# Will this change to a Trainium2 kernel pass its check?

The kernel runs 3 model parts in a row (siglip, confl, internlm) on the 8 cores of one Trainium2 chip. It is written with Tile and Bass and kept as a source tree under src/, which a build step joins into one file. The check builds it, runs it in the instruction-level simulator with the race detector on, and compares the outputs with a reference. The source before the change passes.

## The change

~~~diff
--- a/src/common/attention.py
+++ b/src/common/attention.py
@@ -52,7 +52,7 @@
 def out(nc, a, s, n, i, mix, bias, dh, rows):
     nc.vector.wait_ge(s.at_v, n + i + 1)
     nc.vector.tensor_scalar(mix(i % 2, i // 4), region(a, i, dh, rows), bias(i % 2), None, ALU.add).then_inc(s.at_x, 1)
-def run(nc, a, s, n, q, k, v, mix, bias, dh, rows, idle, ahead):
+def run(nc, a, s, n, q, k, v, mix, bias, dh, rows, idle, between):
     score(nc, a, s, n, 0, q, k)
     peak(nc, a, s, n, 0)
     power(nc, a, s, n, 0)
@@ -69,10 +69,10 @@
                 peak(nc, a, s, n, i + 2)
             turn(nc, a, s, n, i)
             keep(nc, a, s, n, i)
-        if i == COMBOS:
-            ahead()
         if i:
             weigh(nc, a, s, n, i - 1, v, dh, rows)
             if (i - 1) % 4 > 1:
                 out(nc, a, s, n, i - 1, mix, bias, dh, rows)
+        for step in between.get(i, ()):
+            step()
 
--- a/src/common/mlp.py
+++ b/src/common/mlp.py
@@ -18,12 +18,13 @@
         hooks.get(m, lambda: None)()
 def pieces(D):
     return [(u, lo, min(512, D - lo)) for u in range(2) for lo in range(0, D, 512)]
-def down(nc, a, s, h, n, D, lhs, sizes, w, ready, loaded, both, hooks, later=None):
+def steps(nc, a, s, h, n, D, lhs, sizes, w, ready, loaded, both, later=None):
     t, part, count = nc.tensor, a[f"part{h}"], len(pieces(D)) // 2
-    t.wait_ge(*loaded)
-    t.wait_ge(s.dn_act, n[1])
-    t.wait_ge(s.dn_dve, n[2])
-    for q, (u, lo, cols) in enumerate(pieces(D)):
+    def step(q, u, lo, cols):
+        if q == 0:
+            t.wait_ge(*loaded)
+            t.wait_ge(s.dn_act, n[1])
+            t.wait_ge(s.dn_dve, n[2])
         ps, dve = a.f32(2 + q % 2, cols), both and q % 2
         if q > 1:
             t.wait_ge(*((s.dn_dve, n[2] + q // 2) if dve else (s.dn_act, n[1] + (q // 2 if both else q - 1))))
@@ -36,12 +37,15 @@
         eng.wait_ge(s.dn_pe, n[0] + q + 1)
         out = part[:, u, lo : lo + cols]
         (eng.tensor_copy(out, ps) if dve else eng.copy(out, ps)).then_inc(s.dn_dve if dve else s.dn_act, 1)
+        if q % count == count - 1:
+            copies = n[1] + (q // 2 if both else q) + 1, n[2] + ((q + 1) // 2 if both else 0)
+            send = lambda: scatter(nc, a, s, h, u, D, copies)
+            send() if later is None else later.append(send)
+    return [lambda q=q, p=p: step(q, *p) for q, p in enumerate(pieces(D))]
+def down(todo, hooks):
+    for q, step in enumerate(todo):
+        step()
         hooks.get(q, lambda: None)()
-        if q % count == count - 1:
-            u and hooks.get("last", lambda: None)()
-            copies = n[1] + (q // 2 if both else q) + 1, n[2] + ((q + 1) // 2 if both else 0)
-            send = lambda u=u, copies=copies: scatter(nc, a, s, h, u, D, copies)
-            send() if later is None else later.append(send)
 def scatter(nc, a, s, h, u, D, copies):
     nc.gpsimd.wait_ge(s.dn_act, copies[0])
     nc.gpsimd.wait_ge(s.dn_dve, copies[1])
--- a/src/common/vectors.py
+++ b/src/common/vectors.py
@@ -42,8 +42,9 @@
         t.wait_ge(*load)
     for j in range(0, n, per):
         ps, k = a.f32(banks[j // per]), min(per, n - j)
-        if j // per > 1 or (j and banks[0] == banks[1]):
-            t.wait_ge(act[0], act[1] + j // per - (banks[0] != banks[1]))
+        before = [i for i in range(j // per) if banks[i] == banks[j // per]]
+        if before:
+            t.wait_ge(act[0], act[1] + before[-1] + 1)
         for i in range(k):
             x = t.matmul(ps[:, i * W : i * W + W], a["selg"][:, :], rows[:, j + i, :], start=True, stop=True, skip_group_check=True)
         x.then_inc(pe[0], 1)
--- a/src/confl/attn.py
+++ b/src/confl/attn.py
@@ -1,7 +1,7 @@
 from src.common import attention, mlp
-from src.confl import plan
+from src.confl import chain, plan
 from src.confl.config import D, DH
-def run(nc, a, s, stream, n, outs, pieces):
+def run(nc, a, s, stream, n, outs, pieces, k0):
     nc.tensor.wait_ge(s.rot_dve, 8)
     nc.tensor.wait_ge(s.rot_act, 4)
     rows = lambda hd: slice(64 * hd, 64 * hd + 64)
@@ -9,10 +9,12 @@
     k = lambda hd: a["kT"][:, 0, :]
     v = lambda c, hd: a["V"][:, c, hd * DH : hd * DH + DH]
     mix = lambda hd, h: a["mixT"][rows(hd), 0, h * 256 : h * 256 + 256]
-    out = lambda h: project(nc, a, s, stream, h, outs, tuple(x + h * y for x, y in zip(pieces, (4, 2, 2))))
-    attention.run(nc, a, s, n, q, k, v, mix, lambda hd: 0.0, DH, 64, 5, lambda: out(0))
-    out(1)
-def project(nc, a, s, stream, h, outs, pieces):
+    out = lambda h, both: project(nc, a, s, stream, h, outs, tuple(x + h * y for x, y in zip(pieces, (4, 2, 2))), both)
+    half0 = out(0, True)
+    attention.run(nc, a, s, n, q, k, v, mix, lambda hd: 0.0, DH, 64, 5, {5: half0[0:2], 6: half0[2:4]})
+    chain.collect(nc, a, s, 0, k0, 1.0)
+    mlp.down(out(1, False), {})
+def project(nc, a, s, stream, h, outs, pieces, both):
     lhs = lambda m, u: a["mixT"][:, 0, h * 256 + u * 128 : h * 256 + u * 128 + 128]
-    mlp.down(nc, a, s, h, pieces, D, lhs, [128], a["cw_o"], [(s.at_x, outs + 2 * h + 2)], stream.at(plan.WO), True, {})
+    return mlp.steps(nc, a, s, h, pieces, D, lhs, [128], a["cw_o"], [(s.at_x, outs + 2 * h + 2)], stream.at(plan.WO), both)
 
--- a/src/confl/conv.py
+++ b/src/confl/conv.py
@@ -62,5 +62,5 @@
             nc.scalar.activation(a["mixT"][:, 0, h * 256 : h * 256 + 256], a.b16(5 + h, 256), ACT.Silu, bias=vec("b_dw"), scale=vec("g_dw")).then_inc(s.cv_act, 1)
 def project(nc, a, s, stream, h, pieces, hooks):
     lhs = lambda m, u: a["mixT"][:, 0, h * 256 + u * 128 : h * 256 + u * 128 + 128]
-    mlp.down(nc, a, s, h, pieces, D, lhs, [128], a["cw_pw2"], [(s.cv_act, h + 1)], stream.at(plan.PW2), True, hooks)
+    mlp.down(mlp.steps(nc, a, s, h, pieces, D, lhs, [128], a["cw_pw2"], [(s.cv_act, h + 1)], stream.at(plan.PW2), True), hooks)
 
--- a/src/confl/ff.py
+++ b/src/confl/ff.py
@@ -8,5 +8,5 @@
 def down(nc, a, s, stream, h, f, n, pieces, load, hooks, later=None):
     lhs = lambda m, u: a[f"hid{h}"][:, m, u * 128 : u * 128 + 128]
     ready = [(s.up_act, n + m + 1) for m in range(len(FF))]
-    mlp.down(nc, a, s, h, pieces, D, lhs, FF, a[f"cw_{f}down"], ready, stream.at(load), False, hooks, later=later)
+    mlp.down(mlp.steps(nc, a, s, h, pieces, D, lhs, FF, a[f"cw_{f}down"], ready, stream.at(load), False, later), hooks)
 
--- a/src/confl/plan.py
+++ b/src/confl/plan.py
@@ -1,6 +1,7 @@
 from concourse import bass
 from src.confl.config import TAPS
-(F1UP, F1DOWN, WQ, WK, WV, WO, COS, SIN, B_F1, B_O, PW1U, PW1G, PW2, B_PW2, F2UP, F2DOWN, B_F2, NORMS) = range(15, 33)
+(F1UP, F1DOWN, WQ, WK, WV, WO, COS, SIN, B_F1, B_O, PW1U, PW1G, PW2, B_PW2, B_F2, NORMS) = range(15, 31)
+F2UP, F2DOWN = 51, 52
 ROW = {"b_f1down": (B_F1, 4), "b_o": (B_O, 5), "b_pw2": (B_PW2, 6), "b_f2down": (B_F2, 7)}
 NORM = ("f1", "a", "c", "f2", "out")
 def vectors(vec, row, ins, pid):
@@ -31,10 +32,11 @@
         put(PW1U + i, a["cw_pw1"][:, i, :, :], rows(g("w_pw1"), 8)[:, :, bass.ds(pid * 128 + 1024 * i, 128)])
     put(PW2, a["cw_pw2"][:, :, :], rows(g("w_pw2"), 1))
     row("b_pw2")
-    put(F2UP, a["cw_f2up"][:, :, :], rows(g("w_f2up"), 8))
-    put(F2DOWN, a["cw_f2down"][:, :, :], rows(g("w_f2down"), 4))
     row("b_f2down")
     for i, n in enumerate(NORM):
         for j in range(2):
             put(NORMS + 2 * i + j, a["rowL"][:, 2 * i + j, :], g(("g_", "b_")[j] + n).rearrange("(g w) -> g w", g=4))
+def load_last(nc, a, stream, ins):
+    stream.load(nc.sync, F2UP, a["cw_f2up"][:, :, :], rows(ins["confl_w_f2up"], 8))
+    stream.load(nc.sync, F2DOWN, a["cw_f2down"][:, :, :], rows(ins["confl_w_f2down"], 4))
 
--- a/src/internlm/plan.py
+++ b/src/internlm/plan.py
@@ -1,8 +1,8 @@
-FIRST = 42
-KEY = (*range(FIRST, FIRST + 6), FIRST + 7, FIRST + 15)
-VALS = (FIRST + 6, FIRST + 8, FIRST + 16, FIRST + 17)
-W = FIRST + 9
-WO = FIRST + 18
+FIRST = 40
+KEY = (*range(FIRST, FIRST + 6), FIRST + 7, FIRST + 8)
+VALS = (FIRST + 6, FIRST + 9, FIRST + 10, FIRST + 19)
+W = FIRST + 13
+WO = FIRST + 20
 KB, KQ, VB = 16, 8, 32
 def vectors(vec, row, ins):
     for t in range(2):
@@ -16,15 +16,12 @@
 def values(nc, a, stream, ins, c):
     src = ins["internlm_v_past"].rearrange("b k s e -> s (b k) e")
     stream.load(nc.sync, VALS[c], a[f"v{c}"][:, :, :], src[:, VB * c : VB * c + VB, :])
-def weights(nc, a, stream, ins):
-    lo, i = 0, W
-    for n in ("w_q", "w_k", "w_v"):
-        w = ins[f"internlm_{n}"]
+def weights(nc, a, stream, ins, which):
+    for i in which:
+        w, lo = ins[f"internlm_w_{'qkv'[i]}"], (0, 256, 384)[i]
         for t in range(2):
             out = a["iw_qkv"][:, 8 * t : 8 * t + 8, lo : lo + w.shape[1]]
-            stream.load(nc.sync, i, out, w[1024 * t : 1024 * t + 1024, :].rearrange("(p c) n -> p c n", c=8))
-            i += 1
-        lo += w.shape[1]
+            stream.load(nc.sync, W + 2 * i + t, out, w[1024 * t : 1024 * t + 1024, :].rearrange("(p c) n -> p c n", c=8))
 def last(nc, a, stream, ins):
     stream.load(nc.sync, WO, a["iw_o"][:, :, :], ins["internlm_w_o"].rearrange("(g p) n -> p g n", p=128))
 
--- a/src/prologue.py
+++ b/src/prologue.py
@@ -37,20 +37,22 @@
     wait(s.sct[1][1], 2)
     iplan.values(nc, a, stream, ins, 0)
     wait(s.sct[0][1], 3)
-    iplan.keys(nc, a, stream, ins, range(6, 7))
+    iplan.keys(nc, a, stream, ins, range(6, 8))
     wait(s.sct[1][1], 3)
     iplan.values(nc, a, stream, ins, 1)
     wait(s.gat[1], 3)
-    iplan.weights(nc, a, stream, ins)
-    iplan.keys(nc, a, stream, ins, range(7, 8))
+    iplan.values(nc, a, stream, ins, 2)
+    cplan.load_last(nc, a, stream, ins)
     wait(s.gat[1], 4)
-    iplan.values(nc, a, stream, ins, 2)
+    iplan.weights(nc, a, stream, ins, range(1))
+    wait(s.conv, 1)
+    iplan.weights(nc, a, stream, ins, range(1, 3))
     wait(s.sct[1][1], 6)
     iplan.values(nc, a, stream, ins, 3)
     iplan.last(nc, a, stream, ins)
 def columns(nc, a, s, vt, vc):
-    vectors.columns(nc, a, vt, a["rowT"], a.f32(4, vt.w), (s.vec_in3, 16 * len(vt.loads)), s.vec_pe)
-    vectors.keep(nc, a.f32(4, vt.w), a["taps"][:, :], (s.vec_pe, 3), s.vec_dve)
+    vectors.columns(nc, a, vt, a["rowT"], a.f32(0, vt.w), (s.vec_in3, 16 * len(vt.loads)), s.vec_pe)
+    vectors.keep(nc, a.f32(0, vt.w), a["taps"][:, :], (s.vec_pe, 3), s.vec_dve)
     vectors.keep(nc, a["colC"][:, 0 : vc.w], a["vecC"][:, 0 : vc.w], (s.vec_in2, 16 * len(vc.loads)), s.vec_dve)
     for eng in (nc.scalar, nc.vector):
         eng.wait_ge(s.vec_dve, 3)
--- a/src/schedule.py
+++ b/src/schedule.py
@@ -31,17 +31,17 @@
     start.run(nc, a, s, stream, S("b_q"), finish)
     sattn.run(nc, a, s, stream)
     table(nc, a, ACT.Gelu_apprx_tanh, 0)
-    schain.collect(nc, a, s, 0)
     schain.settle(nc, a, s, 0)
     own.launch(nc, a, s, 0, 0, 288)
-    nc.tensor.wait_ge(s.at_x, 4)
+    prologue.columns(nc, a, s, vt, vc)
     tables.norms(nc, a, s, stream)
+    schain.collect(nc, a, s, 1)
+    schain.settle(nc, a, s, 1)
+    own.launch(nc, a, s, 1, 0, 288)
     nc.vector.wait_ge(s.tab_act, 11)
     nc.tensor.wait_ge(s.tab_act, 11)
-    prologue.columns(nc, a, s, vt, vc)
-    schain.collect(nc, a, s, 1)
     up_bias = a["vecS"][:, vs.col["b_up"] : vs.col["b_up"] + 4], S("b_up_t")
-    sff.up(nc, a, s, stream, 0, up_bias, {0: lambda: schain.settle(nc, a, s, 1), 1: lambda: own.launch(nc, a, s, 1, 0, 288)})
+    sff.up(nc, a, s, stream, 0, up_bias, {})
     tables.expand(nc, a, s, stream, a["taps"])
     cqkv.clear(nc, a, s)
     sff.down(nc, a, s, stream, 0, {})
@@ -50,32 +50,33 @@
     table(nc, a, ACT.Silu, 1)
     tables.turn(nc, a, s)
     up1 = lambda h, hooks: ff.up(nc, a, s, stream, h, "f1", 10 + 4 * h, 2, C("b_f1up"), cplan.F1UP, hooks)
-    down1 = lambda h, hooks: ff.down(nc, a, s, stream, h, "f1", 10 + 4 * h, (24 + 4 * h, 18 + 4 * h, 6), cplan.F1DOWN, hooks)
+    down1 = lambda h, hooks: ff.down(nc, a, s, stream, h, "f1", 10 + 4 * h, (24 + 4 * h, 21 + 4 * h, 3), cplan.F1DOWN, hooks)
     up1(0, {2: lambda: take(1), 3: lambda: go(1, 1, 0)})
     down1(0, {0: lambda: out(1, 1)})
     nc.tensor.wait_ge(s.tab_dve, 3)
     key(0)
     up1(1, {1: lambda: got(0, 2, 0.5), 2: lambda: go(0, 2, 1), 3: lambda: own.launch(nc, a, s, 0, 2, 256, False)})
     down1(1, {})
-    cqkv.project(nc, a, s, stream, 0, 3, (26, 6), C1, {1: lambda: got(1, 2, 0.5), 2: lambda: go(1, 2, 1)})
+    cqkv.project(nc, a, s, stream, 0, 3, (29, 3), C1, {1: lambda: got(1, 2, 0.5), 2: lambda: go(1, 2, 1)})
     out(1, 2)
     cqkv.rotate(nc, a, s, 0)
-    cqkv.project(nc, a, s, stream, 1, 3, (26, 6), C1)
+    cqkv.project(nc, a, s, stream, 1, 3, (29, 3), C1)
     table(nc, a, ACT.Exp, 2)
     cqkv.rotate(nc, a, s, 1)
     for h in range(2):
         outputs.send(nc, s, full[0], a[f"y0_{h}"][:, :], h, s.yout0)
-    attn.run(nc, a, s, stream, 8, 4, (32, 26, 6))
+    attn.run(nc, a, s, stream, 8, 4, (32, 29, 3), 3)
     table(nc, a, ACT.Sigmoid, 3)
-    for h in range(2):
-        got(h, 3, 1.0)
-        go(h, 3, 2)
-        out(h, 3)
+    go(0, 3, 2)
+    out(0, 3)
     key(1)
-    nc.tensor.wait_ge(s.dn_act, 30)
-    nc.tensor.wait_ge(s.dn_dve, 10)
+    got(1, 3, 1.0)
+    go(1, 3, 2)
+    out(1, 3)
+    key(2)
+    nc.tensor.wait_ge(s.dn_act, 35)
+    nc.tensor.wait_ge(s.dn_dve, 5)
     conv.glu(nc, a, s, stream, 0, 4, C1)
-    key(2)
     conv.glu(nc, a, s, stream, 1, 4, C1)
     table(nc, a, ACT.Silu, 4)
     nc.tensor.wait_ge(s.kt_act, 6)
@@ -86,7 +87,7 @@
     conv.norm(nc, a, s, C1)
     nc.tensor.wait_ge(s.kt_act, 10)
     for j, h in enumerate((1, 0)):
-        conv.project(nc, a, s, stream, h, (40 + 4 * j, 30 + 2 * j, 10 + 2 * j), {})
+        conv.project(nc, a, s, stream, h, (40 + 4 * j, 35 + 2 * j, 5 + 2 * j), {})
     nc.tensor.wait_ge(s.cv_dve, 4)
     for h in (1, 0):
         got(h, 4, 1.0)
@@ -94,7 +95,7 @@
         out(h, 4)
         key(6 - h)
     up2 = lambda j, h, hooks: ff.up(nc, a, s, stream, h, "f2", 18 + 4 * j, 5, C("b_f2up"), cplan.F2UP, hooks)
-    down2 = lambda j, h, hooks, later=None: ff.down(nc, a, s, stream, h, "f2", 18 + 4 * j, (48 + 4 * j, 34 + 4 * j, 14), cplan.F2DOWN, hooks, later)
+    down2 = lambda j, h, hooks, later=None: ff.down(nc, a, s, stream, h, "f2", 18 + 4 * j, (48 + 4 * j, 39 + 4 * j, 9), cplan.F2DOWN, hooks, later)
     for t in range(2):
         iqkv.fold(nc, a, s, stream, C(f"ilm_g{t}"), t)
     up2(0, 1, {})
--- a/src/siglip/attn.py
+++ b/src/siglip/attn.py
@@ -1,5 +1,5 @@
-from src.common import attention, exchange, mlp, own, vectors
-from src.siglip import plan
+from src.common import attention, exchange, mlp
+from src.siglip import chain, plan
 from src.siglip.config import D, DH
 def run(nc, a, s, stream):
     q = lambda hd, t: a["qT"][:, hd, t * 128 : t * 128 + 128]
@@ -10,21 +10,14 @@
     for sem in (s.qk_dve, s.qk_act, s.v_act, s.v_dve):
         nc.tensor.wait_ge(sem, 2)
     nc.gpsimd.wait_ge(s.v_pe, 4)
-    nc.gpsimd.wait_ge(s.res_pe, 2)
     exchange.credit(nc, s, s.free, *(a[n][:] for n in ("recv0", "recv1", "hall0", "hall1")))
     nc.gpsimd.wait_ge(s.free, exchange.ARRIVE)
-    nc.tensor.wait_ge(s.res_act, 2)
-    attention.run(nc, a, s, 0, q, k, v, mix, bias, DH, 0, 5, lambda: project(nc, a, s, stream, 0))
-    project(nc, a, s, stream, 1)
-    loaded = [stream.at(i) for i in (plan.BO, plan.BD, plan.GM, plan.BM)]
-    vectors.spread(nc, a, (4, 7, 4, 7), a["brow"][:, 0:4, :], a["normS"], loaded, (s.tab_pe, 0), (s.tab_act, 0))
-    nc.tensor.wait_ge(s.tab_act, 4)
-    nc.vector.wait_ge(s.res_act, 2)
-    nc.vector.wait_ge(s.tab_act, 4)
-    for h in range(2):
-        own.prepare(nc, a, h, a["normS"][:, 0, :])
-def project(nc, a, s, stream, h):
+    half0 = project(nc, a, s, stream, 0, True)
+    attention.run(nc, a, s, 0, q, k, v, mix, bias, DH, 0, 5, {5: half0[0:2], 6: half0[2:4], 7: half0[4:6]})
+    chain.collect(nc, a, s, 0)
+    mlp.down(project(nc, a, s, stream, 1, False), {})
+def project(nc, a, s, stream, h, both):
     lhs = lambda m, u: a["mixT"][:, m, h * 256 + u * 128 : h * 256 + u * 128 + 128]
     ready = [(s.at_x, 2 * h + 1), (s.at_x, 2 * h + 2)]
-    mlp.down(nc, a, s, h, (6 * h, 3 * h, 3 * h), D, lhs, [128, 128], a["sw_o"], ready, stream.at(plan.WO), True, {})
+    return mlp.steps(nc, a, s, h, (6 * h, 3 * h, 3 * h), D, lhs, [128, 128], a["sw_o"], ready, stream.at(plan.WO), both)
 
--- a/src/siglip/entry.py
+++ b/src/siglip/entry.py
@@ -1,5 +1,7 @@
 from concourse import bass, mybir
+from src.common import own, vectors
 from src.common.rsqrt import rsqrt
+from src.siglip import plan
 from src.siglip.config import EPS, K, W
 ALU = mybir.AluOpType
 CUT = 5
@@ -38,17 +40,25 @@
     nc.scalar.copy(out[:, 0:CUT, :], view(0, CUT)).then_inc(s.n1_act, 1)
     nc.vector.wait_ge(s.n1_pe, 2 * t + 2)
     nc.vector.tensor_copy(out[:, CUT:K, :], view(2, K - CUT)).then_inc(s.n1_evd, 1)
+def norms(nc, a, s, stream):
+    nc.tensor.wait_ge(s.n1_act, 4)
+    nc.tensor.wait_ge(s.n1_evd, 4)
+    loaded = [stream.at(i) for i in (plan.BO, plan.BD, plan.GM, plan.BM)]
+    vectors.spread(nc, a, range(4), a["brow"][:, 0:4, :], a["normS"], loaded, (s.tab_pe, 0), (s.tab_act, 0))
 def residual_load(nc, a, s, ins, pid):
     for t in range(4):
         nc.gpsimd.dma_start(out=a["x64"][16 * t : 16 * t + 16, :], in_=ins["siglip_x"][bass.ds(pid * 16 + 128 * t, 16), :]).then_inc(s.res_in, 16)
 def residual(nc, a, s):
     nc.tensor.wait_ge(s.res_in, 64)
-    nc.tensor.wait_ge(s.qk_act, 2)
+    nc.tensor.wait_ge(s.tab_act, 4)
     for h in range(2):
-        ps, r = a.f32(5 + h, W), slice(32 * h, 32 * h + 32)
+        ps, r = a.f32(h, W), slice(32 * h, 32 * h + 32)
         for g in range(4):
             i = nc.tensor.matmul(ps[32 * g : 32 * g + 32, :], a["ident"][r, r], a["x64"][r, W * g : W * g + W], start=True, stop=True, skip_group_check=True)
         i.then_inc(s.res_pe, 1)
         nc.scalar.wait_ge(s.res_pe, h + 1)
         nc.scalar.copy(a["xown"][:, h, 0:W], ps).then_inc(s.res_act, 1)
+    nc.vector.wait_ge(s.res_act, 2)
+    for h in range(2):
+        own.prepare(nc, a, h, a["normS"][:, 0, :])
 
--- a/src/siglip/ff.py
+++ b/src/siglip/ff.py
@@ -11,5 +11,5 @@
     lhs = lambda m, u: a[f"hid{h}"][0 : FF[m], m, u * 128 : u * 128 + 128]
     ready = [(s.up_act, 5 * h + m + 1) for m in range(5)]
     nc.tensor.wait_ge(*stream.at(plan.DOWN_T))
-    mlp.down(nc, a, s, h, (12 + 6 * h, 6 + 6 * h, 6), D, lhs, FF, a["sw_down"], ready, stream.at(plan.DOWN), False, hooks)
+    mlp.down(mlp.steps(nc, a, s, h, (12 + 6 * h, 9 + 6 * h, 3), D, lhs, FF, a["sw_down"], ready, stream.at(plan.DOWN), False), hooks)
 
--- a/src/siglip/qkv.py
+++ b/src/siglip/qkv.py
@@ -10,7 +10,7 @@
         x = nc.gpsimd.memset(a[n][64:128, :, :], 0.0)
     x.then_inc(s.zero, 1)
 def fold(nc, a, s, stream):
-    t, w, ps, bias = nc.tensor, a["sw_qkv"], a.f32(0, 6), a["biasA"]
+    t, w, ps, bias = nc.tensor, a["sw_qkv"], folded(a), a["biasA"]
     t.wait_ge(s.col_act, 1)
     for i in range(3):
         t.wait_ge(*stream.at(plan.WQ + i))
@@ -19,6 +19,8 @@
             for c in range(K):
                 x = t.matmul(out, w[:, i, c, hd * DH : hd * DH + DH], bias[:, c : c + 1], start=c == 0, stop=c == K - 1, skip_group_check=True)
     x.then_inc(s.fold_pe, 1)
+def folded(a):
+    return a.bank[3][:, 256:262]
 def scale(nc, a, s, stream, i):
     nc.vector.wait_ge(s.col_act, 1)
     nc.vector.wait_ge(*stream.at(plan.WQ + i))
@@ -32,7 +34,7 @@
     x.then_inc(s.fold_k, 1)
 def biases(nc, a, s, rows):
     nc.vector.wait_ge(s.fold_pe, 1)
-    nc.vector.tensor_tensor(a["qkvb"][0:DH, :], a.f32(0, 6)[0:DH, :], rows[0:DH, 0:6], ALU.add).then_inc(s.fold_dve, 1)
+    nc.vector.tensor_tensor(a["qkvb"][0:DH, :], folded(a)[0:DH, :], rows[0:DH, 0:6], ALU.add).then_inc(s.fold_dve, 1)
 def keys(nc, a, s, h):
     t, h1, w = nc.tensor, a["h1"], a["sg_qkv"]
     t.wait_ge(s.n1_act, 2 * h + 2)
@@ -62,6 +64,7 @@
     t, h1, w = nc.tensor, a["h1"], a["sg_qkv"]
     t.wait_ge(s.fold_w, 2)
     t.wait_ge(s.fold_dve, 1)
+    t.wait_ge(s.res_act, 2)
     for u in range(4):
         ps = a.f32(u, QKV)
         for c in range(K):
--- a/src/siglip/start.py
+++ b/src/siglip/start.py
@@ -12,12 +12,13 @@
         if pair == 0:
             qkv.scale_k(nc, a, s, stream)
             finish()
+            qkv.fold(nc, a, s, stream)
         else:
             qkv.scale(nc, a, s, stream, 2)
+            qkv.biases(nc, a, s, rows)
+            entry.norms(nc, a, s, stream)
         qkv.keys(nc, a, s, pair)
-    qkv.fold(nc, a, s, stream)
-    qkv.biases(nc, a, s, rows)
+    entry.residual(nc, a, s)
     qkv.keep(nc, a, s)
     qkv.values(nc, a, s)
-    entry.residual(nc, a, s)
 
~~~

## Review

The change spreads half 0's projection over earlier passes of the attention loop, moves the fold and residual of siglip, renumbers load slots and drops a wait in schedule.py. What order of phases does src/schedule.py set before the change, and which waits stand between them?

~~~text
$ cat -n src/schedule.py | sed -n '1,80p'
1	from concourse import mybir
2	from src import prologue
3	from src.common import outputs, own, plan, vectors
4	from src.common.arena import Arena
5	from src.common.sems import Sems
6	from src.common.stream import Stream
7	from src.common.warm import table, warm
8	from src.confl import attn, chain, conv, ff, tables
9	from src.confl import plan as cplan
10	from src.confl import qkv as cqkv
11	from src.internlm import keys, mix, scores, spread
12	from src.internlm import qkv as iqkv
13	from src.siglip import attn as sattn
14	from src.siglip import chain as schain
15	from src.siglip import ff as sff
16	from src.siglip import start
17	ACT = mybir.ActivationFunctionType
18	BF = mybir.dt.bfloat16
19	def blocks(nc, a, s, stream, vs, vc, vt, full):
20	    S, C = (lambda n: a["vecS"][:, vs.col[n] :]), (lambda n: a["vecC"][:, vc.col[n] :])
21	    C1 = lambda n: C(n)[:, 0:1]
22	    key = lambda c: keys.chunk(nc, a, s, stream, c, (4, 7))
23	    got = lambda h, k, factor: chain.collect(nc, a, s, h, k, factor)
24	    take = lambda h: chain.handover(nc, a, s, h, 1, 288)
25	    go = lambda h, k, n: chain.settle(nc, a, s, h, k, n)
26	    out = lambda h, k: own.launch(nc, a, s, h, k, 256)
27	    def finish():
28	        vectors.keep(nc, a.f32(7, vs.w), a["vecS"][:, 0 : vs.w], (s.vec_pe, 2), s.vec_dve)
29	        for eng in (nc.scalar, nc.vector, nc.tensor):
30	            eng.wait_ge(s.vec_dve, 1)
31	    start.run(nc, a, s, stream, S("b_q"), finish)
32	    sattn.run(nc, a, s, stream)
33	    table(nc, a, ACT.Gelu_apprx_tanh, 0)
34	    schain.collect(nc, a, s, 0)
35	    schain.settle(nc, a, s, 0)
36	    own.launch(nc, a, s, 0, 0, 288)
37	    nc.tensor.wait_ge(s.at_x, 4)
38	    tables.norms(nc, a, s, stream)
39	    nc.vector.wait_ge(s.tab_act, 11)
40	    nc.tensor.wait_ge(s.tab_act, 11)
41	    prologue.columns(nc, a, s, vt, vc)
42	    schain.collect(nc, a, s, 1)
43	    up_bias = a["vecS"][:, vs.col["b_up"] : vs.col["b_up"] + 4], S("b_up_t")
44	    sff.up(nc, a, s, stream, 0, up_bias, {0: lambda: schain.settle(nc, a, s, 1), 1: lambda: own.launch(nc, a, s, 1, 0, 288)})
45	    tables.expand(nc, a, s, stream, a["taps"])
46	    cqkv.clear(nc, a, s)
47	    sff.down(nc, a, s, stream, 0, {})
48	    sff.up(nc, a, s, stream, 1, up_bias, {3: lambda: take(0), 4: lambda: go(0, 1, 0)})
49	    sff.down(nc, a, s, stream, 1, {1: lambda: out(0, 1)})
50	    table(nc, a, ACT.Silu, 1)
51	    tables.turn(nc, a, s)
52	    up1 = lambda h, hooks: ff.up(nc, a, s, stream, h, "f1", 10 + 4 * h, 2, C("b_f1up"), cplan.F1UP, hooks)
53	    down1 = lambda h, hooks: ff.down(nc, a, s, stream, h, "f1", 10 + 4 * h, (24 + 4 * h, 18 + 4 * h, 6), cplan.F1DOWN, hooks)
54	    up1(0, {2: lambda: take(1), 3: lambda: go(1, 1, 0)})
55	    down1(0, {0: lambda: out(1, 1)})
56	    nc.tensor.wait_ge(s.tab_dve, 3)
57	    key(0)
58	    up1(1, {1: lambda: got(0, 2, 0.5), 2: lambda: go(0, 2, 1), 3: lambda: own.launch(nc, a, s, 0, 2, 256, False)})
59	    down1(1, {})
60	    cqkv.project(nc, a, s, stream, 0, 3, (26, 6), C1, {1: lambda: got(1, 2, 0.5), 2: lambda: go(1, 2, 1)})
61	    out(1, 2)
62	    cqkv.rotate(nc, a, s, 0)
63	    cqkv.project(nc, a, s, stream, 1, 3, (26, 6), C1)
64	    table(nc, a, ACT.Exp, 2)
65	    cqkv.rotate(nc, a, s, 1)
66	    for h in range(2):
67	        outputs.send(nc, s, full[0], a[f"y0_{h}"][:, :], h, s.yout0)
68	    attn.run(nc, a, s, stream, 8, 4, (32, 26, 6))
69	    table(nc, a, ACT.Sigmoid, 3)
70	    for h in range(2):
71	        got(h, 3, 1.0)
72	        go(h, 3, 2)
73	        out(h, 3)
74	    key(1)
75	    nc.tensor.wait_ge(s.dn_act, 30)
76	    nc.tensor.wait_ge(s.dn_dve, 10)
77	    conv.glu(nc, a, s, stream, 0, 4, C1)
78	    key(2)
79	    conv.glu(nc, a, s, stream, 1, 4, C1)
80	    table(nc, a, ACT.Silu, 4)
~~~

Which semaphores and banks does the attention loop use?

~~~text
$ cat -n src/common/attention.py | sed -n '1,80p'
1	from concourse import mybir
2	from src.common.warm import warm
3	ALU = mybir.AluOpType
4	ACT = mybir.ActivationFunctionType
5	AX = mybir.AxisListType
6	COMBOS = 8
7	PV = ((2, 3), (4, 7))
8	def score(nc, a, s, n, i, q, k):
9	    if n + i > 1:
10	        nc.tensor.wait_ge(s.at_e, n + i - 1)
11	    nc.tensor.matmul(a.f32(i % 2), q(i % 2, i // 2), k(i % 2), start=True, stop=True).then_inc(s.at_s, 1)
12	def peak(nc, a, s, n, i):
13	    nc.vector.wait_ge(s.at_s, n + i + 1)
14	    nc.vector.tensor_reduce(a["sm"][:, i % 4, 0:1], a.f32(i % 2), AX.X, ALU.max, negate=True).then_inc(s.at_m, 1)
15	def power(nc, a, s, n, i):
16	    sm = a["sm"][:, i % 4, :]
17	    nc.scalar.wait_ge(s.at_m, n + i + 1)
18	    if n + i > 2:
19	        nc.scalar.wait_ge(s.at_t, n + i - 2)
20	    nc.scalar.activation(a["P"][:, i % 3, :], a.f32(i % 2), ACT.Exp, bias=sm[:, 0:1], accum_out=sm[:, 1:2]).then_inc(s.at_e, 1)
21	def scale(nc, a, s, n, i):
22	    v, sm = nc.vector, a["sm"][:, i % 4, :]
23	    v.wait_ge(s.at_e, n + i + 1)
24	    v.reciprocal(sm[:, 2:3], sm[:, 1:2])
25	    v.drain()
26	    if n + i > 2:
27	        v.wait_ge(s.at_t, n + i - 2)
28	    v.tensor_scalar(a["inverse"][:, i % 3, :], a["ident"][:, :], sm[:, 2:3], None, ALU.mult).then_inc(s.at_p, 1)
29	def turn(nc, a, s, n, i):
30	    t, P, ps = nc.tensor, a["P"][:, i % 3, :], a.f32(5 + i % 2)
31	    t.wait_ge(s.at_p, n + i + 1)
32	    if n + i > 1:
33	        t.wait_ge(s.at_c, n + i - 1)
34	    for c in range(4):
35	        x = t.matmul(ps[:, c * 128 : c * 128 + 128], P[:, c * 128 : c * 128 + 128], a["inverse"][:, i % 3, :], start=True, stop=True, skip_group_check=True)
36	    x.then_inc(s.at_t, 1)
37	def keep(nc, a, s, n, i):
38	    nc.scalar.wait_ge(s.at_t, n + i + 1)
39	    if n + i > 1:
40	        nc.scalar.wait_ge(s.at_v, n + i - 1)
41	    nc.scalar.copy(a["PT"][:, i % 2, :], a.f32(5 + i % 2)).then_inc(s.at_c, 1)
42	def region(a, i, dh, rows):
43	    lo = rows * (i % 2)
44	    return a.bank[PV[i // 4][i % 2]][lo : lo + dh, 0:256]
45	def weigh(nc, a, s, n, i, v, dh, rows):
46	    nc.tensor.wait_ge(s.at_c, n + i + 1)
47	    c0 = (i // 2 % 2) * 128
48	    po = region(a, i, dh, rows)[:, c0 : c0 + 128]
49	    for c in range(4):
50	        x = nc.tensor.matmul(po, v(c, i % 2), a["PT"][:, i % 2, c * 128 : c * 128 + 128], start=c == 0, stop=c == 3, skip_group_check=True)
51	    x.then_inc(s.at_v, 1)
52	def out(nc, a, s, n, i, mix, bias, dh, rows):
53	    nc.vector.wait_ge(s.at_v, n + i + 1)
54	    nc.vector.tensor_scalar(mix(i % 2, i // 4), region(a, i, dh, rows), bias(i % 2), None, ALU.add).then_inc(s.at_x, 1)
55	def run(nc, a, s, n, q, k, v, mix, bias, dh, rows, idle, ahead):
56	    score(nc, a, s, n, 0, q, k)
57	    peak(nc, a, s, n, 0)
58	    power(nc, a, s, n, 0)
59	    score(nc, a, s, n, 1, q, k)
60	    peak(nc, a, s, n, 1)
61	    warm(nc, a, idle, PV[0][0])
62	    for i in range(COMBOS + 1):
63	        if i < COMBOS:
64	            if i + 1 < COMBOS:
65	                power(nc, a, s, n, i + 1)
66	            scale(nc, a, s, n, i)
67	            if i + 2 < COMBOS:
68	                score(nc, a, s, n, i + 2, q, k)
69	                peak(nc, a, s, n, i + 2)
70	            turn(nc, a, s, n, i)
71	            keep(nc, a, s, n, i)
72	        if i == COMBOS:
73	            ahead()
74	        if i:
75	            weigh(nc, a, s, n, i - 1, v, dh, rows)
76	            if (i - 1) % 4 > 1:
77	                out(nc, a, s, n, i - 1, mix, bias, dh, rows)
~~~

src/common/attention.py lines 7 to 77 place scores in banks 0 and 1, turns in 5 and 6, weighed values in 2, 3, then 4, 7. Which waits, banks and counts do down and scatter of src/common/mlp.py hold?

~~~text
$ cat -n src/common/mlp.py | sed -n '1,60p'
1	from concourse import mybir
2	from src.common import exchange, tokens
3	from src.common.exchange import ARRIVE
4	ACT = mybir.ActivationFunctionType
5	def up(nc, a, s, h, n, K, w, sizes, func, bias, arrived, loaded, hooks):
6	    t, hall, hid = nc.tensor, a[f"hall{h}"], a[f"hid{h}"]
7	    t.wait_ge(s.gat[h], ARRIVE * arrived)
8	    t.wait_ge(*loaded)
9	    for m, rows in enumerate(sizes):
10	        ps = a.f32((n + m) % 2, 256)
11	        if n + m > 1:
12	            t.wait_ge(s.up_act, n + m - 1)
13	        for c in range(K):
14	            i = t.matmul(ps[0:rows, :], w(c, m), tokens.half(hall, c), start=c == 0, stop=c == K - 1)
15	        i.then_inc(s.up_pe, 1)
16	        nc.scalar.wait_ge(s.up_pe, n + m + 1)
17	        nc.scalar.activation(hid[0:rows, m, :], ps[0:rows, :], func, bias=bias(m)[0:rows, 0:1]).then_inc(s.up_act, 1)
18	        hooks.get(m, lambda: None)()
19	def pieces(D):
20	    return [(u, lo, min(512, D - lo)) for u in range(2) for lo in range(0, D, 512)]
21	def down(nc, a, s, h, n, D, lhs, sizes, w, ready, loaded, both, hooks, later=None):
22	    t, part, count = nc.tensor, a[f"part{h}"], len(pieces(D)) // 2
23	    t.wait_ge(*loaded)
24	    t.wait_ge(s.dn_act, n[1])
25	    t.wait_ge(s.dn_dve, n[2])
26	    for q, (u, lo, cols) in enumerate(pieces(D)):
27	        ps, dve = a.f32(2 + q % 2, cols), both and q % 2
28	        if q > 1:
29	            t.wait_ge(*((s.dn_dve, n[2] + q // 2) if dve else (s.dn_act, n[1] + (q // 2 if both else q - 1))))
30	        for m, rows in enumerate(sizes):
31	            if q == 0 or (u == 1 and lo == 0):
32	                t.wait_ge(*ready[m] if q == 0 else ready[-1])
33	            i = t.matmul(ps, lhs(m, u), w[0:rows, m, lo : lo + cols], start=m == 0, stop=m == len(sizes) - 1)
34	        i.then_inc(s.dn_pe, 1)
35	        eng = nc.vector if dve else nc.scalar
36	        eng.wait_ge(s.dn_pe, n[0] + q + 1)
37	        out = part[:, u, lo : lo + cols]
38	        (eng.tensor_copy(out, ps) if dve else eng.copy(out, ps)).then_inc(s.dn_dve if dve else s.dn_act, 1)
39	        hooks.get(q, lambda: None)()
40	        if q % count == count - 1:
41	            u and hooks.get("last", lambda: None)()
42	            copies = n[1] + (q // 2 if both else q) + 1, n[2] + ((q + 1) // 2 if both else 0)
43	            send = lambda u=u, copies=copies: scatter(nc, a, s, h, u, D, copies)
44	            send() if later is None else later.append(send)
45	def scatter(nc, a, s, h, u, D, copies):
46	    nc.gpsimd.wait_ge(s.dn_act, copies[0])
47	    nc.gpsimd.wait_ge(s.dn_dve, copies[1])
48	    exchange.scatter(nc, s, a[f"recv{h}"][:, u : u + 1, 0:D], a[f"part{h}"][:, u : u + 1, 0:D], s.sct[h][u])
~~~

The change lets bank reuse in src/common/vectors.py follow a list of earlier banks. What do spread, columns and keep do, and on which counts do they wait?

~~~text
$ cat -n src/common/vectors.py | sed -n '1,75p'
1	class Vectors:
2	    def __init__(self):
3	        self.n, self.w, self.col, self.loads, self.cuts = 0, 0, {}, [], []
4	    def add(self, name, ap, k=1, blocks=1, starts=(0,)):
5	        n = ap.shape[0]
6	        self.col[name] = self.w
7	        self.loads.append((self.n, n, ap))
8	        for b in range(blocks):
9	            m = n // blocks
10	            for c in range(k):
11	                self.cuts += [(self.w, self.n + b * m + c, m // k, k, p) for p in starts]
12	                self.w += 1
13	        self.n += n
14	class Columns:
15	    def __init__(self):
16	        self.w, self.col, self.loads = 0, {}, []
17	    def add(self, name, ap, k=1):
18	        self.col[name] = self.w
19	        self.loads.append((self.w, k, ap))
20	        self.w += k
21	def load_columns(eng, vec, tile, sem):
22	    for lo, k, ap in vec.loads:
23	        eng.dma_start(out=tile[:, lo : lo + k], in_=ap.rearrange("(p k) -> p k", k=k)).then_inc(sem, 16)
24	def load(eng, vec, row, sem):
25	    for lo, n, ap in vec.loads:
26	        eng.dma_start(out=row[:, lo : lo + n], in_=ap.rearrange("(r n) -> r n", r=1)).then_inc(sem, 16)
27	def columns(nc, a, vec, row, ps, loaded, sem, part=slice(None)):
28	    t, one = nc.tensor, a["ident"][0:1, 0:1]
29	    if not part.start:
30	        t.matmul(ps, a["ident"][:, :], a["sel"][:, 0, 16:17].broadcast_to([128, vec.w]), start=True, stop=True, skip_group_check=True)
31	    t.wait_ge(*loaded)
32	    for w, lo, n, k, p in vec.cuts[part]:
33	        x = t.matmul(ps[p : p + n, w : w + 1], row[:, lo : lo + (n - 1) * k + 1 : k], one, start=True, stop=True, skip_group_check=True)
34	    x.then_inc(sem, 1)
35	def keep(nc, ps, out, ready, sem):
36	    nc.vector.wait_ge(*ready)
37	    nc.vector.tensor_copy(out, ps).then_inc(sem, 1)
38	def spread(nc, a, banks, rows, out, loaded, pe, act):
39	    t, n, W = nc.tensor, rows.shape[1], rows.shape[2]
40	    per = 512 // W
41	    for load in loaded:
42	        t.wait_ge(*load)
43	    for j in range(0, n, per):
44	        ps, k = a.f32(banks[j // per]), min(per, n - j)
45	        if j // per > 1 or (j and banks[0] == banks[1]):
46	            t.wait_ge(act[0], act[1] + j // per - (banks[0] != banks[1]))
47	        for i in range(k):
48	            x = t.matmul(ps[:, i * W : i * W + W], a["selg"][:, :], rows[:, j + i, :], start=True, stop=True, skip_group_check=True)
49	        x.then_inc(pe[0], 1)
50	        nc.scalar.wait_ge(pe[0], pe[1] + j // per + 1)
51	        nc.scalar.copy(out[:, j : j + k, :], ps[:, 0 : k * W].rearrange("p (i w) -> p i w", i=k)).then_inc(act[0], 1)
~~~

src/common/vectors.py lines 43 to 51 gave spread as k matmuls per pass, filling columns 0 to k times W of that pass's bank, and the change puts the fold result in bank 3 at 256 to 262 beside spread's banks 0 to 3. Hazards: that overlap, residual in banks 0 and 1, recounted dn_act and dn_dve. What order does start.run give?

~~~text
$ cat -n src/siglip/start.py | sed -n '1,40p'
1	from src.siglip import entry, plan, qkv
2	def run(nc, a, s, stream, rows, finish):
3	    for pair in range(2):
4	        for j in range(2):
5	            entry.statistics(nc, a, 2 * pair + j, stream.at(plan.X0 + 2 * pair + j))
6	        entry.normalize(nc, a, s, pair)
7	        if pair == 0:
8	            qkv.scale(nc, a, s, stream, 0)
9	        for j in range(2):
10	            entry.turn(nc, a, s, 2 * pair + j)
11	            entry.keep(nc, a, s, 2 * pair + j)
12	        if pair == 0:
13	            qkv.scale_k(nc, a, s, stream)
14	            finish()
15	        else:
16	            qkv.scale(nc, a, s, stream, 2)
17	        qkv.keys(nc, a, s, pair)
18	    qkv.fold(nc, a, s, stream)
19	    qkv.biases(nc, a, s, rows)
20	    qkv.keep(nc, a, s)
21	    qkv.values(nc, a, s)
22	    entry.residual(nc, a, s)
~~~

The fold result in bank 3 columns 256 to 262 has a writer on tensor and a vector reader in biases; src/common/vectors.py spread has no wait for that reader. Which waits, banks and increments does src/siglip/entry.py hold around n1_act, n1_evd and residual?

~~~text
$ cat -n src/siglip/entry.py | sed -n '1,60p'
1	from concourse import bass, mybir
2	from src.common.rsqrt import rsqrt
3	from src.siglip.config import EPS, K, W
4	ALU = mybir.AluOpType
5	CUT = 5
6	def statistics(nc, a, t, loaded):
7	    v, x, st = nc.vector, a["xnat"][:, t, :], a["st1"][:, t, :, :]
8	    v.wait_ge(*loaded)
9	    for i in range(3):
10	        v.bn_stats(st[:, i, :], x[:, i * 384 : i * 384 + 384])
11	    v.drain()
12	    v.bn_aggr(a["mv1"][:, t, :], st)
13	def normalize(nc, a, s, pair):
14	    v, mv, nx = nc.vector, a["mv1"], a["nx1"][:, pair, :]
15	    v.drain()
16	    v.tensor_scalar(nx, mv[:, 2 * pair : 2 * pair + 2, 1], -1.0, -EPS, ALU.mult, ALU.add)
17	    r = rsqrt(v, nx, a["nw1"][:, pair, :, :])
18	    v.drain()
19	    for j in range(2):
20	        t = 2 * pair + j
21	        if pair:
22	            v.wait_ge(s.n1_pe, 2 * j + 2)
23	        v.tensor_scalar(a[f"xn1_{j}"][:, :], a["xnat"][:, t, :], mv[:, t, 0:1], r[:, j : j + 1], ALU.subtract, ALU.mult).then_inc(s.n1_dve, 1)
24	def turn(nc, a, s, t):
25	    p, xn = nc.tensor, a[f"xn1_{t % 2}"][:, :].rearrange("r (p c) -> r c p", c=K)
26	    p.wait_ge(s.n1_dve, t + 1)
27	    for first, last, b, sem in ((0, CUT, 0, s.n1_act), (CUT, K, 2, s.n1_evd)):
28	        if t > 1:
29	            p.wait_ge(sem, t - 1)
30	        for c in range(first, last):
31	            o = (c - first) * 128
32	            i = p.transpose(a.b16(b + t % 2)[:, o : o + 128], xn[:, c, :], a["ident"][:, :])
33	        i.then_inc(s.n1_pe, 1)
34	def keep(nc, a, s, t):
35	    out = a["h1"][:, :, t * 128 : t * 128 + 128]
36	    view = lambda b, n: a.b16(b + t % 2)[:, 0 : n * 128].rearrange("p (c t) -> p c t", c=n)
37	    nc.scalar.wait_ge(s.n1_pe, 2 * t + 1)
38	    nc.scalar.copy(out[:, 0:CUT, :], view(0, CUT)).then_inc(s.n1_act, 1)
39	    nc.vector.wait_ge(s.n1_pe, 2 * t + 2)
40	    nc.vector.tensor_copy(out[:, CUT:K, :], view(2, K - CUT)).then_inc(s.n1_evd, 1)
41	def residual_load(nc, a, s, ins, pid):
42	    for t in range(4):
43	        nc.gpsimd.dma_start(out=a["x64"][16 * t : 16 * t + 16, :], in_=ins["siglip_x"][bass.ds(pid * 16 + 128 * t, 16), :]).then_inc(s.res_in, 16)
44	def residual(nc, a, s):
45	    nc.tensor.wait_ge(s.res_in, 64)
46	    nc.tensor.wait_ge(s.qk_act, 2)
47	    for h in range(2):
48	        ps, r = a.f32(5 + h, W), slice(32 * h, 32 * h + 32)
49	        for g in range(4):
50	            i = nc.tensor.matmul(ps[32 * g : 32 * g + 32, :], a["ident"][r, r], a["x64"][r, W * g : W * g + W], start=True, stop=True, skip_group_check=True)
51	        i.then_inc(s.res_pe, 1)
52	        nc.scalar.wait_ge(s.res_pe, h + 1)
53	        nc.scalar.copy(a["xown"][:, h, 0:W], ps).then_inc(s.res_act, 1)
~~~

The hazard on bank 3 between the vector read in biases and the tensor write in spread is open. Which engine, banks and semaphores do fold, scale, biases, keys, keep and values of src/siglip/qkv.py use?

~~~text
$ cat -n src/siglip/qkv.py | sed -n '1,80p'
1	from concourse import mybir
2	from src.siglip import plan
3	from src.siglip.config import DH, HEADS, K, QKV, SCALE
4	ALU = mybir.AluOpType
5	ACT = mybir.ActivationFunctionType
6	BANKS = (4, 7, 5, 6)
7	def clear(nc, a, s):
8	    nc.gpsimd.wait_ge(s.vec_pe, 2)
9	    for n in ("sw_o", "qT", "kT", "mixT"):
10	        x = nc.gpsimd.memset(a[n][64:128, :, :], 0.0)
11	    x.then_inc(s.zero, 1)
12	def fold(nc, a, s, stream):
13	    t, w, ps, bias = nc.tensor, a["sw_qkv"], a.f32(0, 6), a["biasA"]
14	    t.wait_ge(s.col_act, 1)
15	    for i in range(3):
16	        t.wait_ge(*stream.at(plan.WQ + i))
17	        for hd in range(HEADS):
18	            out = ps[0:DH, 2 * i + hd : 2 * i + hd + 1]
19	            for c in range(K):
20	                x = t.matmul(out, w[:, i, c, hd * DH : hd * DH + DH], bias[:, c : c + 1], start=c == 0, stop=c == K - 1, skip_group_check=True)
21	    x.then_inc(s.fold_pe, 1)
22	def scale(nc, a, s, stream, i):
23	    nc.vector.wait_ge(s.col_act, 1)
24	    nc.vector.wait_ge(*stream.at(plan.WQ + i))
25	    gain = a["gainA"][:, :].unsqueeze(2).broadcast_to([128, K, QKV])
26	    nc.vector.tensor_tensor(a["sg_qkv"][:, i, :, :], a["sw_qkv"][:, i, :, :], gain, ALU.mult).then_inc(s.fold_w, 1)
27	def scale_k(nc, a, s, stream):
28	    nc.scalar.wait_ge(s.col_act, 1)
29	    nc.scalar.wait_ge(*stream.at(plan.WK))
30	    for c in range(K):
31	        x = nc.scalar.activation(a["sg_qkv"][:, 1, c, :], a["sw_qkv"][:, 1, c, :], ACT.Copy, scale=a["gainA"][:, c : c + 1])
32	    x.then_inc(s.fold_k, 1)
33	def biases(nc, a, s, rows):
34	    nc.vector.wait_ge(s.fold_pe, 1)
35	    nc.vector.tensor_tensor(a["qkvb"][0:DH, :], a.f32(0, 6)[0:DH, :], rows[0:DH, 0:6], ALU.add).then_inc(s.fold_dve, 1)
36	def keys(nc, a, s, h):
37	    t, h1, w = nc.tensor, a["h1"], a["sg_qkv"]
38	    t.wait_ge(s.n1_act, 2 * h + 2)
39	    t.wait_ge(s.n1_evd, 2 * h + 2)
40	    for g in range(4):
41	        i, hd = g // 2, g % 2
42	        t.wait_ge(*((s.fold_w, 1), (s.fold_k, 1))[i])
43	        ps = a.f32(BANKS[g])[0:DH, h * 256 : h * 256 + 256]
44	        for c in range(K):
45	            x = t.matmul(ps, w[:, i, c, hd * DH : hd * DH + DH], h1[:, c, h * 256 : h * 256 + 256], start=c == 0, stop=c == K - 1, skip_group_check=True)
46	        x.then_inc(s.qk_pe, 1)
47	def keep(nc, a, s):
48	    nc.vector.wait_ge(s.fold_dve, 1)
49	    for eng in (nc.vector, nc.scalar, nc.tensor):
50	        eng.wait_ge(s.zero, 1)
51	    for g in range(4):
52	        i, hd = g // 2, g % 2
53	        ps, b = a.f32(BANKS[g])[0:DH, :], a["qkvb"][0:DH, g : g + 1]
54	        if i:
55	            nc.scalar.wait_ge(s.fold_dve, 1)
56	            nc.scalar.wait_ge(s.qk_pe, 5 + g)
57	            nc.scalar.activation(a["kT"][0:DH, hd, :], ps, ACT.Identity, bias=b).then_inc(s.qk_act, 1)
58	        else:
59	            nc.vector.wait_ge(s.qk_pe, 5 + g)
60	            nc.vector.tensor_scalar(a["qT"][0:DH, hd, :], ps, b, SCALE, ALU.add, ALU.mult).then_inc(s.qk_dve, 1)
61	def values(nc, a, s):
62	    t, h1, w = nc.tensor, a["h1"], a["sg_qkv"]
63	    t.wait_ge(s.fold_w, 2)
64	    t.wait_ge(s.fold_dve, 1)
65	    for u in range(4):
66	        ps = a.f32(u, QKV)
67	        for c in range(K):
68	            x = t.matmul(ps, h1[:, c, u * 128 : u * 128 + 128], w[:, 2, c, :], start=c == 0, stop=c == K - 1)
69	        x.then_inc(s.v_pe, 1)
70	        eng, sem = ((nc.scalar, s.v_act), (nc.vector, s.v_dve))[u % 2]
71	        eng.wait_ge(s.v_pe, u + 1)
72	        (eng.tensor_copy if u % 2 else eng.copy)(a["V"][:, u, 0:QKV], ps).then_inc(sem, 1)
~~~

src/siglip/entry.py lines 39 to 40 put the fourth n1_evd increment on vector ahead of scale and biases, so n1_evd does not order the biases read before spread's bank 3 write. Does any other wait on fold_dve, tab_act, tab_pe, or fold_pe, or a load of brow, order it?

~~~text
$ grep -rnE 'fold_dve|fold_pe|tab_act|tab_pe|brow|normS|res_act|res_pe|fold_w\b' src
src/schedule.py:39:    nc.vector.wait_ge(s.tab_act, 11)
src/schedule.py:40:    nc.tensor.wait_ge(s.tab_act, 11)
src/common/plan.py:18:                ("vecC", F, 128, 96), ("taps", F, 128, 17), ("brow", BF, 4, 8, 288), ("qkvb", F, 128, 6), ("biasL", BF, 128, 4, 256))
src/common/plan.py:44:    yield chain(86272, 94464, ("normS", BF, 128, 4, 288), ("normL", BF, 128, 8, 256))
src/common/sems.py:4:v_act v_dve res_pe res_act vec_in cst_dve vec_pe vec_dve rot_pe rot_dve
src/common/sems.py:5:rot_act tab_pe tab_dve tab_act glu_pe glu_act glu_dve cv_pe cv_dve cv_tr
src/common/sems.py:6:cv_act sent kt_pe kt_act il_pe il_dve il_act il_sq fold_dve il_fold
src/common/sems.py:7:fold_pe fold_w fold_k hand_pe y_dve""".split()
src/confl/tables.py:28:    x.then_inc(s.tab_pe, 1)
src/confl/tables.py:29:    v.wait_ge(s.tab_pe, 12)
src/confl/tables.py:35:    vectors.spread(nc, a, (4, 7, 4, 7), a["rowL"][:, 0:8, :], a["normL"], loaded, (s.tab_pe, 4), (s.tab_act, 4))
src/confl/tables.py:36:    nc.tensor.wait_ge(s.tab_act, 8)
src/confl/tables.py:37:    vectors.spread(nc, a, (4,), a["rowL"][:, 8:10, :], a["normO"], (), (s.tab_pe, 8), (s.tab_act, 8))
src/confl/tables.py:38:    vectors.spread(nc, a, (7, 7), a["brow"][:, 4:8, 0:256], a["biasL"], (), (s.tab_pe, 9), (s.tab_act, 9))
src/confl/plan.py:20:    row = lambda n: put(ROW[n][0], a["brow"][:, ROW[n][1], 0:256], g(n).rearrange("(g w) -> g w", g=4))
src/siglip/chain.py:8:    own.normalize(nc, a, s, h, 0, W, EPS, a["normS"][:, 2, :], a["normS"][:, 3, :])
src/siglip/chain.py:9:    own.prepare(nc, a, h, a["normS"][:, 1, :])
src/siglip/attn.py:13:    nc.gpsimd.wait_ge(s.res_pe, 2)
src/siglip/attn.py:16:    nc.tensor.wait_ge(s.res_act, 2)
src/siglip/attn.py:20:    vectors.spread(nc, a, (4, 7, 4, 7), a["brow"][:, 0:4, :], a["normS"], loaded, (s.tab_pe, 0), (s.tab_act, 0))
src/siglip/attn.py:21:    nc.tensor.wait_ge(s.tab_act, 4)
src/siglip/attn.py:22:    nc.vector.wait_ge(s.res_act, 2)
src/siglip/attn.py:23:    nc.vector.wait_ge(s.tab_act, 4)
src/siglip/attn.py:25:        own.prepare(nc, a, h, a["normS"][:, 0, :])
src/siglip/plan.py:29:        put(i, a["brow"][:, i - BO, :], g(n).rearrange("(g w) -> g w", g=4))
src/siglip/qkv.py:21:    x.then_inc(s.fold_pe, 1)
src/siglip/qkv.py:26:    nc.vector.tensor_tensor(a["sg_qkv"][:, i, :, :], a["sw_qkv"][:, i, :, :], gain, ALU.mult).then_inc(s.fold_w, 1)
src/siglip/qkv.py:34:    nc.vector.wait_ge(s.fold_pe, 1)
src/siglip/qkv.py:35:    nc.vector.tensor_tensor(a["qkvb"][0:DH, :], a.f32(0, 6)[0:DH, :], rows[0:DH, 0:6], ALU.add).then_inc(s.fold_dve, 1)
src/siglip/qkv.py:42:        t.wait_ge(*((s.fold_w, 1), (s.fold_k, 1))[i])
src/siglip/qkv.py:48:    nc.vector.wait_ge(s.fold_dve, 1)
src/siglip/qkv.py:55:            nc.scalar.wait_ge(s.fold_dve, 1)
src/siglip/qkv.py:63:    t.wait_ge(s.fold_w, 2)
src/siglip/qkv.py:64:    t.wait_ge(s.fold_dve, 1)
src/siglip/entry.py:51:        i.then_inc(s.res_pe, 1)
src/siglip/entry.py:52:        nc.scalar.wait_ge(s.res_pe, h + 1)
src/siglip/entry.py:53:        nc.scalar.copy(a["xown"][:, h, 0:W], ps).then_inc(s.res_act, 1)
~~~

The order of the accesses to bank 3 may also rest on what the loads BO, BD, GM and BM wait for. Which waits and slots stand in src/siglip/plan.py before brow is filled?

~~~text
$ cat -n src/siglip/plan.py | sed -n '1,60p'
1	from src.siglip.config import DH
2	X0, X1, X2, X3, WQ, WK, WV, UP, DOWN, DOWN_T, WO, BO, BD, GM, BM = range(15)
3	def vectors(vec, ins):
4	    g = lambda n: ins[f"siglip_{n}"]
5	    for n in ("b_a", "g_a"):
6	        vec.add(n, g(n), 9)
7	    for n in ("b_q", "b_k", "b_v"):
8	        vec.add(n, g(n), 1, 2)
9	    vec.add("b_up", g("b_up")[0:512], 4)
10	    vec.add("b_up_t", g("b_up")[512:538])
11	def rows(w, k):
12	    return w.rearrange("(p c) n -> p c n", c=k)
13	def load(nc, a, stream, ins):
14	    g = lambda n: ins[f"siglip_{n}"]
15	    x = g("x").rearrange("(t p) n -> p t n", p=128)
16	    for t in range(4):
17	        stream.load(nc.sync, X0 + t, a["xnat"][:, t, :], x[:, t, :])
18	    for i, n in enumerate(("w_q", "w_k", "w_v")):
19	        stream.load(nc.sync, WQ + i, a["sw_qkv"][:, i, :, :], rows(g(n), 9))
20	def load_rest(nc, a, s, stream, ins):
21	    g = lambda n: ins[f"siglip_{n}"]
22	    put = lambda i, out, in_: stream.load(nc.sync, i, out, in_)
23	    put(UP, a["sw_up"][:, :, :], rows(g("w_up"), 9))
24	    put(DOWN, a["sw_down"][:, 0:4, :], rows(g("w_down")[0:512, :], 4))
25	    put(DOWN_T, a["sw_down"][0:26, 4, :], g("w_down")[512:538, :])
26	    nc.sync.wait_ge(s.zero, 1)
27	    put(WO, a["sw_o"][0:DH, :, :], g("w_o").rearrange("(h p) n -> p h n", p=DH))
28	    for i, n in ((BO, "b_o"), (BD, "b_down"), (GM, "g_m"), (BM, "b_m")):
29	        put(i, a["brow"][:, i - BO, :], g(n).rearrange("(g w) -> g w", g=4))
~~~

The overlap of columns 0 to 288 with 256 to 262 in bank 3 depends on how the arena maps f32 and bank. How does src/common/arena.py define them?

~~~text
$ cat -n src/common/arena.py | sed -n '1,70p'
1	import math
2	from concourse import mybir
3	BF16, F32 = mybir.dt.bfloat16, mybir.dt.float32
4	SIZE = {BF16: 2, F32: 4}
5	BANKS = 8
6	class Arena:
7	    def __init__(self, nc, nbytes):
8	        self.nc = nc
9	        slab = nc.alloc_sbuf_tensor("arena", [128, nbytes], mybir.dt.uint8)
10	        self.base, self.nbytes = nc.lookup_mloc(slab).addr, nbytes
11	        self.t = {}
12	        self.bank = [nc.alloc_psum_tensor(f"bank{i}", [128, 512], F32) for i in range(BANKS)]
13	    def place(self, table):
14	        for name, (offset, shape, dtype) in table.items():
15	            need = math.prod(shape[1:]) * SIZE[dtype]
16	            assert offset % 32 == 0 and offset + need <= self.nbytes, (name, offset, need)
17	            assert name not in self.t, name
18	            self.t[name] = self.nc.alloc_sbuf_tensor_at(name, shape, dtype, offset=self.base + offset)
19	    def listed(self, names, banks, without=()):
20	        names = [n for n in self.t if n not in without] if names is None else names.split()
21	        return [self.t[n][(slice(None),) * len(self.t[n].shape)] for n in names] + [self.bank[b][:, :] for b in banks]
22	    def __getitem__(self, name):
23	        return self.t[name]
24	    def f32(self, i, n=512):
25	        return self.bank[i][:, 0:n]
26	    def b16(self, i, n=1024):
27	        return self.bank[i][:, :].bitcast(BF16)[:, 0:n]
~~~

The reads and grep showed no wait by tensor on fold_dve before spread; the fold_dve waits are at src/siglip/qkv.py lines 48, 55 and 64, and the siglip brow loads follow a wait of sync on zero. Does the detector order by byte or by bank?

~~~text
$ grep -rnE '[Rr]ace.?detect|happens.before|vector clock|detect_race' docs
(library or docs, not printed)
~~~

The grep in docs pointed to docs/trainium-docs/memories/02-psum.md lines 189 and 206, which speak of bank sharing by two engines and say that a bank is to be guarded by quadrant, not by address, which the detector enforces. Does that page say whether same-bank reads against a matmul write are refused?

~~~text
$ cat -n docs/trainium-docs/memories/02-psum.md | sed -n '180,215p'
(library or docs, not printed)
~~~

The documentation page says that the detector raises a conflict for accesses of two engines to the same bank and quadrant that nothing orders, whichever bytes they touch. Does the check report the unordered bank 3 access of biases and spread?

## Verdict

1. The change writes the siglip fold into bank 3, columns 256 to 262, during pair 0, and reads it in biases on vector in pair 1. entry.norms then spreads normS through banks 0 to 3, 288 columns each.
2. Before, fold used bank 0; values waits fold_dve 1 (qkv.py line 64) before writing bank 0. The normS spread used banks 4 and 7 after attention.
3. Now norms on tensor waits n1_act 4, n1_evd 4 and the brow loads. The fourth n1_evd increment (entry.py line 40) precedes scale and biases on vector. The loads wait on s.zero (siglip/plan.py line 26). The fold_dve wait in values comes later. Spread finds no earlier use of bank 3. Its write to columns 0 to 288 is unordered with the biases read, on the same bytes: this risk weighs most and likely fires.
4. Closed: fold follows finish, whose tensor wait on vec_dve covers the earlier vector read of bank 3. Residual waits tab_act 4; values wait res_act 2. Half 0 of the projection waits at_x before banks 2 and 3. The dn counts continue 9/3, 21/3, 29/3, 35/5, 39/9.
5. Open, weighed low: users of v3 and of the mix loads were not read.

Forecast: data race.

## The check

~~~text
tile_stack_siglip_confl_internlm.py: 41 modules, 1446 lines
E   concourse.bass_interp.WorkerRaceCondition: Worker process crashed during simulation: 1 (exit code 1), 2 (exit code 1), 3 (exit code 1), 4 (exit code 1), 5 (exit code 1), 6 (exit code 1), 7 (exit code 1), 8 (exit code 1)
E   Worker 1 raised bass_rust.PsumBankConflict: PSUM bank conflict (core 0): DVE READ(bank3) and the earlier PE WRITE(bank3) both use PSUM bank 3, partitions 0-31, and nothing orders them: the earlier instruction is PE instruction #160 and engine DVE is only synchronized with PE instructions through #156. Two engines may not access one 2048-byte PSUM bank within the same 32-partition quadrant at the same time, reads included and whether or not their bytes overlap (here partitions 0-127 on PE and 0-71 on DVE): the bank is one single-ported RAM per partition and the hardware does not arbitrate. On trn2 the NEFF runs to completion and NRT reports TRAINIUM_NC_ERROR_TYPE_PSUM_COLLISION (NRT_EXEC_COMPLETED_WITH_ERR, code 1004), a colliding read can return corrupted data and a colliding Activation or DVE write is mostly dropped; measured for every pairing of a PE write, an Activation read or write and a DVE read or write in one block, clean across quadrants and across banks. Order the two with a semaphore wait, or put them on different banks. (neuron-cc's scheduler fences such pairs, in a p
E   Prior Instruction I-685 :  PE Matmult out=[dt.float32@bank3_set:[[512, 128], [1, 288]]] in=[dt.bfloat16@timed_kernel/brow_109_set+864:[[2304, 4], [1, 288]], dt.bfloat16@timed_kernel/selg_97_set:[[128, 4], [1, 128]]] start_tensor_calc=True stop_tensor_calc=True tile_size=(32, 128) tile_position=(0, 0)  update:S[tab_pe]++1 layer=timed_kernel
E   Current Instruction I-669 : DVE TensorTensor wait:S[fold_pe]>=1 out=[dt.float32@timed_kernel/qkvb_110_set:[[6, 72], [1, 6]]] in=[dt.float32@bank3_set+256:[[512, 72], [1, 6]], dt.float32@timed_kernel/vecS_106_set+18:[[64, 72], [1, 6]]] op=AluOpType.add  update:S[fold_dve]++1 layer=timed_kernel
E   Prior WRITE AP: PhysicalAccessPattern(ap=[[512, 128], [1, 288]], offset=0, dtype=dt.float32, dynamic_ap_info=None, memref='bank3', memsetref='bank3_set', shape_register=None, bass_ap=None)
E   Current READ AP: PhysicalAccessPattern(ap=[[512, 72], [1, 6]], offset=256, dtype=dt.float32, dynamic_ap_info=None, memref='bank3', memsetref='bank3_set', shape_register=None, bass_ap=None)
E   Prior Instruction Traceback:
E     File "test_sim_stack_siglip_confl_internlm.py", line 1161, in test_tile_stack_siglip_confl_internlm
E       _rtest()
E     File "test_sim_stack_siglip_confl_internlm.py", line 867, in test_tile_stack_siglip_confl_internlm
E       _ret = tile_stack_siglip_confl_internlm_kernel(tc, ins, outs)
E     File "src/main.py:6, in tile_stack_siglip_confl_internlm_kernel
E       schedule__run(tc, ins, outs)
E     File "src/schedule.py:149, in schedule__run
E       schedule__blocks(nc, a, s, stream, vs, vc, vt, full)
E     File "src/schedule.py:31, in schedule__blocks
E       siglip_start__run(nc, a, s, stream, S("b_q"), finish)
E     File "src/siglip/start.py:19, in siglip_start__run
E       siglip_entry__norms(nc, a, s, stream)
E     File "src/siglip/entry.py:47, in siglip_entry__norms
E       common_vectors__spread(nc, a, range(4), a["brow"][:, 0:4, :], a["normS"], loaded, (s.tab_pe, 0), (s.tab_act, 0))
E     File "src/common/vectors.py:49, in common_vectors__spread
E       x = t.matmul(ps[:, i * W : i * W + W], a["selg"][:, :], rows[:, j + i, :], start=True, stop=True, skip_group_check=True)
E   Current Instruction Traceback:
E     File "test_sim_stack_siglip_confl_internlm.py", line 1161, in test_tile_stack_siglip_confl_internlm
E       _rtest()
E     File "test_sim_stack_siglip_confl_internlm.py", line 867, in test_tile_stack_siglip_confl_internlm
E       _ret = tile_stack_siglip_confl_internlm_kernel(tc, ins, outs)
E     File "src/main.py:6, in tile_stack_siglip_confl_internlm_kernel
E       schedule__run(tc, ins, outs)
E     File "src/schedule.py:149, in schedule__run
E       schedule__blocks(nc, a, s, stream, vs, vc, vt, full)
E     File "src/schedule.py:31, in schedule__blocks
E       siglip_start__run(nc, a, s, stream, S("b_q"), finish)
E     File "src/siglip/start.py:18, in siglip_start__run
E       siglip_qkv__biases(nc, a, s, rows)
E     File "src/siglip/qkv.py:37, in siglip_qkv__biases
E       nc.vector.tensor_tensor(a["qkvb"][0:siglip_config__DH, :], siglip_qkv__folded(a)[0:siglip_config__DH, :], rows[0:siglip_config__DH, 0:6], siglip_qkv__ALU.add).then_inc(s.fold_dve, 1)
E   (The other workers' errors are in this exception's `raised`, and on stderr.)
1 failed
~~~

## Finding the cause

The check reported the unordered bank 3 access between the vector read in biases and the tensor write in spread, a PsumBankConflict. The patch leaves bank 3 to the fold and moves the fourth normS row to bank 0, where spread itself waits on the scalar copy. Does the kernel pass with these banks?

PsumBankConflict names the DVE read of bank 3 at src/siglip/qkv.py line 37, biases, and the PE write of 128 by 288 there at src/common/vectors.py line 49, called from src/siglip/entry.py line 47. The change moved the fold result to bank 3, columns 256 to 262, and gave spread range(4), so its fourth row covers these columns. DVE is synchronized with PE only through instruction 156, which lies past the fold but short of the write, instruction 160. On tensor, norms waits for n1_act, n1_evd and the loads; the fourth n1_evd increment stands ahead of scale and biases on vector, and on tensor fold_dve is waited for only later, in values. The write can therefore overwrite the fold before biases reads it. The spread call with range(4) set it off together with the fold's move to bank 3.

~~~diff
--- a/src/siglip/entry.py
+++ b/src/siglip/entry.py
@@ -44,7 +44,7 @@
     nc.tensor.wait_ge(s.n1_act, 4)
     nc.tensor.wait_ge(s.n1_evd, 4)
     loaded = [stream.at(i) for i in (plan.BO, plan.BD, plan.GM, plan.BM)]
-    vectors.spread(nc, a, range(4), a["brow"][:, 0:4, :], a["normS"], loaded, (s.tab_pe, 0), (s.tab_act, 0))
+    vectors.spread(nc, a, (0, 1, 2, 0), a["brow"][:, 0:4, :], a["normS"], loaded, (s.tab_pe, 0), (s.tab_act, 0))
 def residual_load(nc, a, s, ins, pid):
     for t in range(4):
         nc.gpsimd.dma_start(out=a["x64"][16 * t : 16 * t + 16, :], in_=ins["siglip_x"][bass.ds(pid * 16 + 128 * t, 16), :]).then_inc(s.res_in, 16)
~~~

The kernel likely passes. Bank 3 keeps the fold until biases has read it, and values waits for fold_dve before its write. The fourth spread row waits for tab_act 1 before bank 0 is written again, and residual still waits for tab_act 4.

~~~text
tile_stack_siglip_confl_internlm.py: 41 modules, 1446 lines
Relative error of output 0 in the simulator: 3.649e-03
Relative error of output 1 in the simulator: 4.975e-03
Relative error of output 2 in the simulator: 6.490e-03
1 passed
~~~

## Why

The change put the siglip fold in bank 3, columns 256 to 262, and gave spread range(4) in entry.norms, so its fourth matmul wrote columns 0 to 288 there. On tensor, norms waits for n1_act, n1_evd and the brow loads; the fourth n1_evd increment precedes biases on vector, so nothing ordered the write against the biases read. PsumBankConflict named these two accesses. With banks (0, 1, 2, 0), the one line altered, the kernel passed; the runs do not separate the shared bank from the shared columns. In these versions the fold's bank held where the first tensor write to it emitted after biases waited for fold_dve, the increment on the biases read, and failed where that write waited for n1_evd and not for fold_dve.

Read before the verdict: src/schedule.py:1-80, src/common/attention.py:1-80, src/common/mlp.py:1-60, src/common/vectors.py:1-75, src/siglip/start.py:1-40, src/siglip/entry.py:1-60, src/siglip/qkv.py:1-80, src/siglip/plan.py:1-60, src/common/arena.py:1-70, docs/trainium-docs/memories/02-psum.md:180-215.
